# Will this change to a Trainium2 kernel pass its check?

The kernel runs 3 model parts in a row (retnet, hunyuan, clip) on the 8 cores of one Trainium2 chip. It is written with Tile and Bass and kept as a source tree under src/, which a build step joins into one file. The check builds it, runs it in the instruction-level simulator with the race detector on, and compares the outputs with a reference. The source before the change passes.

## The change

~~~diff
--- a/src/common/handover.py
+++ b/src/common/handover.py
@@ -2,9 +2,12 @@
 from src.common.names import BF, CORES, P
 def rows_to_all(block, rows, mine, slot, cols=slice(None), read=None):
     return block.broadcast(rows[:, :, cols], mine[:, cols], slot, read=read)
-def own_rows(block, own, mine, slot, run):
-    tiles, n = mine.shape[1], mine.shape[2]
-    return block.broadcast(own, mine, slot, rearrange="R (S j) t f -> S (t j) R f", sizes={"j": run, "t": tiles, "f": n})
+def own_rows(block, own, tiles, slot, run):
+    def build(me):
+        mine = slice(me.core * run, (me.core + 1) * run)
+        places = [own[t * run:(t + 1) * run, :] for t in range(len(tiles))]
+        return [move(ALL_ENGINES, [([x[mine, 0:own.shape[1]]], [me.dst(at, me.core)]) for x, at in zip(tiles, places)])]
+    block.send(slot, build, ALL_ENGINES, list(tiles), [own], popcount(ALL_ENGINES))
 def rows_to_dies(block, tokens, at, mine, slot, run):
     half = P // 2
     def build(me):
--- a/src/common/memory.py
+++ b/src/common/memory.py
@@ -15,7 +15,7 @@
 place("retnet", 160512, recv=24576, tail=24704)
 place("retnet", "retnet.sends", y=3072)
 place("hunyuan", "retnet.keep", w_o_a=16896, own=4096)
-place("hunyuan", "retnet.w_o", heads=8288, w_ck=2976, memx=4096, gap=512, hT=16896)
+place("hunyuan", "retnet.w_o", heads=8288, w_ck=2976, memx=4096, m2=512, hT=16896)
 place("hunyuan", "retnet.w_o", gathered=16896, part=5632)
 place("hunyuan", "hunyuan.part", w_o_b=14080, spare=1792)
 place("hunyuan", "hunyuan.w_mod01", xn=11264)
@@ -57,11 +57,11 @@
         h.w_mod01 h.w_qkv h.w_cv h.early h.m01 h.vectors""",
     "retnet rows": """
         fixed r.keep r.part r.rows r.small r.y r.w_down r.x1 r.recv r.tail
-        h.m01 h.xn h.w_qkv h.heads h.w_ck h.memx h.w_cv h.hT h.early h.vectors""",
+        h.m01 h.xn h.w_qkv h.heads h.w_ck h.memx h.m2 h.w_cv h.hT h.early h.vectors""",
     "hunyuan heads": """
-        fixed h.hT h.own h.heads h.w_ck h.memx h.m01 h.xn h.x h.w_qkv h.early h.w_mod2 h.w_cv h.kept_a h.kept_b h.vectors""",
+        fixed h.hT h.own h.heads h.w_ck h.memx h.m2 h.m01 h.xn h.x h.w_qkv h.early h.w_mod2 h.w_cv h.kept_a h.kept_b h.vectors""",
     "hunyuan attention": """
-        fixed h.w_o_a h.own h.heads h.w_ck h.memx h.m01 h.w_o_b h.pt h.mix h.w_co_b h.memT h.w_cv h.kept_a h.kept_b h.vectors""",
+        fixed h.w_o_a h.own h.heads h.w_ck h.memx h.m2 h.m01 h.w_o_b h.pt h.mix h.w_co_b h.memT h.w_cv h.kept_a h.kept_b h.vectors""",
     "hunyuan cross": "fixed h.w_o_a h.w_o_b h.w_cq h.w_co_a h.w_co_b h.cross h.second1 h.second2 h.x2tok h.kept_a h.kept_b h.vectors h.gathered",
     "hunyuan up": """
         fixed h.w_up h.gathered h.part h.w_down h.gate h.hid h.recv h.t4 h.xb h.u3 h.second2 h.x2tok h.kept_b h.vectors
@@ -93,7 +93,7 @@
         "sum_ps": "7",
     },
     "hunyuan": {
-        "cond": "5", "mod": "653", "heads": "7", "tp": "012", "qk": "34", "vv": "56", "tq": "7", "first_max": "012345012015",
+        "cond": "5", "mod": "603", "heads": "7", "tp": "012", "qk": "34", "vv": "56", "tq": "7", "first_max": "012345012015",
         "s": "01", "st": "24", "row": "7", "pv": "6", "memT": "01", "kv": "45", "kT": "6", "vectors": "6",
         "own": "12", "mixT": "3", "acc": "012", "cq": "01", "css": "2", "cs": "34730147", "ctp": "5", "cpv": "6", "m2T": "2",
         "co": "017", "mean": "3", "gate": "56", "var": "4", "bup": "7", "up": "012345", "x2": "67", "dn": "012345",
--- a/src/hunyuan/config.py
+++ b/src/hunyuan/config.py
@@ -24,7 +24,7 @@
     }
 AREA_OF = {
     "cond": "early", "b01": "early", "bqkv": "early", "sil": "early", "part01": "early",
-    "hrows": "early", "m01": "m01", "mod01": "m01", "own": "own", "memx": "memx", "memT": "memT", "w_ck": "w_ck", "w_cv": "w_cv",
+    "hrows": "early", "m01": "m01", "mod01": "m01", "m2": "m2", "own": "own", "memx": "memx", "memT": "memT", "w_ck": "w_ck", "w_cv": "w_cv",
     "vrows": "vectors", "bckv": "vectors",
     "Kall": "kept_a", "Vall": "kept_a", "mixg": "kept_a", "kc": "kept_a", "vc": "kept_a", "x1T": "kept_a",
     "x1b": "kept_a", "mixT": "kept_a", "qT": "heads", "kT": "heads", "V": "heads", "hT": "hT",
--- a/src/hunyuan/layer.py
+++ b/src/hunyuan/layer.py
@@ -1,9 +1,10 @@
 from src.common.exchange import numbered
-from src.common.names import ACT, BF, rows
+from src.common.handover import own_rows
+from src.common.names import ACT, BF
 from src.common.order import known_at_end, open_gate, run_words
 from src.common.planner import Cost, act, mm
 from src.hunyuan.attn import alloc_attention, alloc_mix, exp_scores, first_max, max_row, score_max, share_mix, weigh_values
-from src.hunyuan.config import D, E, H, HALF, HT, KT, M_TXT, NT, OWN, SL
+from src.hunyuan.config import D, E, H, HALF, HT, KT, M_TXT, NT, OWN, RUN, SL
 from src.hunyuan.cross import (
     add_b_co, alloc_cross, co_part, cq_group, cq_norm, cross_scores, cross_turn, cross_values, text_gain, text_kv,
     text_norm, text_share, text_turn, turn_mix2,
@@ -20,7 +21,7 @@
 from src.hunyuan.vectors import setup_constants, turn_head_vectors, turn_vectors
 STEPS = {
     "t": turn_tiles, "s": ln_stats, "a": ln_apply, "q": qkv_matmul, "n": qkv_norm, "k": qk_turn, "h": turn_head_vectors,
-    "part": lambda L, _: part_mod2(L), "mod": lambda L, i=345: share_mod2(L) if i == 2 else share_mod345(L), "e": first_max,
+    "own": lambda L: own_tokens(L), "part": lambda L, _: part_mod2(L), "mod": lambda L, i=345: share_mod2(L) if i == 2 else share_mod345(L), "e": first_max,
     "E": exp_scores, "V": weigh_values, "M": score_max, "R": max_row, "X": share_mix,
     "w": lambda L, bank, n: L.warm_pe(bank, n), "memT": text_turn,
     "kv": text_kv, "kn": text_norm, "vec": turn_vectors, "f": finish_mod, "base": residual_base, "mix": turn_mix,
@@ -29,16 +30,20 @@
     "cq": cq_group, "bco": add_b_co, "cn": cq_norm, "cs": cross_scores, "cT": cross_turn, "cv": cross_values,
     "load": load_ffn, "sg": split_gate, "mT": turn_mix2, "co": co_part,
 }
+def early_exchanges(L):
+    L.m2 = L.tile("m2", [128, 8, KT])
+    return [L.m2], ["m2", "m2_read"]
 def open_first(L):
-    L.m2 = L.tile("m2", [128, 8, KT])
     L.m345 = L.tile("m345", [128, 8, 3 * KT])
     L.Kall = L.tile("Kall", [128, 8, 2, M_TXT], BF)
     L.Vall = L.tile("Vall", [128, 8, 2, 2, E + 1], BF)
     L.mixg = [L.tile(f"mixg{hf}", [HALF, 8, SL], BF) for hf in range(2)]
-    L.own = L.tile("own", [OWN, 8, 256], BF)
-    L.xown = rows(L.own[:])
-    landing = [L.m2, L.m345, L.Kall, L.Vall, *L.mixg, L.own]
-    L.block = L.exchange.open(landing, ["m2", "m345", "own", "k", "v", "mix0", "mix1"], stream="ffn")
+    L.own = L.tile("own", [OWN, D], BF)
+    landing = [L.m345, L.Kall, L.Vall, *L.mixg, L.own]
+    L.block = L.exchange.open(landing, ["m345", "own", "k", "v", "mix0", "mix1"], reads=1, stream="ffn")
+def own_tokens(L):
+    own_rows(L.block, L.own[:], L.x, "own", RUN)
+    L.block.release("own")
 def prepare(L):
     alloc_qkv_phase(L)
     setup_constants(L)
--- a/src/hunyuan/mod.py
+++ b/src/hunyuan/mod.py
@@ -57,7 +57,9 @@
     L.part2 = L.tile("part2", [128, KT])
     mod_matvec(L, L.wm2, COLS[0:KT], L.part2[:])
 def share_mod2(L):
-    L.block.broadcast(L.m2[:], L.part2[:], "m2", repeat="R p t -> S p R t")
+    L.rows_block.broadcast(L.m2[:], L.part2[:], "m2", read="m2_read", repeat="R p t -> S p R t")
+def mod2_sent(L):
+    L.rows_block.wait_reads("m2_read", 1, [L.part2])
 def share_mod345(L):
     part = L.tile("part345", [128, 3 * KT])
     mod_matvec(L, L.wm345, COLS, part[:])
--- a/src/hunyuan/oproj.py
+++ b/src/hunyuan/oproj.py
@@ -9,7 +9,7 @@
     nc.vector.tensor_tensor(L.gb[:], L.modT[:, 0:KT], L.vecT[:, L.vcol["b_o"]:L.vcol["b_o"] + KT], ALU.mult)
     for m0, m1 in ((0, 6), (6, KT)):
         tp = L.bank("own", [128, 8, OWN], BF)
-        turn(nc, tp, [L.xown[:, 128 * m:128 * m + 128] for m in range(m0, m1)], L.ident)
+        turn(nc, tp, [L.own[:, 128 * m:128 * m + 128] for m in range(m0, m1)], L.ident)
         nc.vector.tensor_tensor(L.xpT[:, m0:m1, :], tp[:, 0:m1 - m0, :], each(L.gb[:, m0:m1], OWN), ALU.add)
 @scoped
 def turn_mix(L, hf):
--- a/src/hunyuan/plan.py
+++ b/src/hunyuan/plan.py
@@ -1,5 +1,5 @@
 ORDER_HEADS = """
-t01 D s2 a2 q0 Y4 s3 a3 n0 q1 Y5 stores t23 h n1 q2 k0 s4 a4 n2 q3 k1 s5 a5 n3 part2 w35 t45 own mod2 q4 k2 n4 q5 k3 n5
+t01 D s2 a2 q0 Y4 s3 a3 n0 q1 Y5 stores t23 h n1 q2 part2 mod2 k0 s4 a4 n2 q3 k1 s5 a5 n3 w35 t45 open q4 k2 n4 own q5 k3 n5
 e10 w63 k4 w62 k5
 """
 ORDER_ATTENTION = """
--- a/src/retnet/layer.py
+++ b/src/retnet/layer.py
@@ -53,11 +53,11 @@
     slots = [f"x1_{b}" for b in later] + numbered(part=NB) + [SENT] + slots
     L.ffn_block = L.exchange.open(landing, slots, stream="ffn")
     share_mix(L, NB - 1)
-def open_rows(L):
+def open_rows(L, landing, slots):
     L.ys = L.tile("ys", [P, NB, CW], BF)
     for b in range(NB):
         L.rows[b] = L.tile("rows", [P, CORES, CW], BF)
-    L.rows_block = L.exchange.open([*L.rows.values()], numbered(row=NB) + [SENT], stream="rows")
+    L.rows_block = L.exchange.open([*L.rows.values(), *landing], numbered(row=NB) + [SENT] + slots, stream="rows")
 def feed_forward(L, order):
     run_words(L, order, STEPS)
 
--- a/src/schedule.py
+++ b/src/schedule.py
@@ -3,14 +3,14 @@
 from src.hunyuan import layer as hunyuan
 from src.hunyuan import loads as hunyuan_loads
 from src.retnet import layer as retnet
-from src.common.handover import LeftOver, own_rows
+from src.common.handover import LeftOver
 from src.common.names import rows
 from src.common.order import known_at_end
 from src.clip.config import CHUNKS, Layer as Clip
 from src.clip.start import first_norm_rows
 from src.clip.vectors import spread_first_vectors
-from src.hunyuan.config import Layer as Hunyuan, RUN
-from src.hunyuan.mod import finish_mod01, matmuls_mod01, mod01_tiles, natural_log, share_mod01, silu_cond
+from src.hunyuan.config import Layer as Hunyuan
+from src.hunyuan.mod import finish_mod01, matmuls_mod01, mod01_tiles, mod2_sent, natural_log, share_mod01, silu_cond
 from src.hunyuan.qkv import alloc_heads, ln_apply, ln_stats
 from src.retnet.ffn import parts_sent, rows_sent, store_rows
 from src.retnet.plan import FFN_FIRST, FFN_LAST, FFN_SECOND, FFN_THIRD
@@ -36,7 +36,8 @@
     hunyuan_loads.prefetch_qkv(h, [r.x1r[b] for b in (1, 2, 3)])
     silu_cond(h)
     retnet.feed_forward(r, FFN_SECOND)
-    retnet.open_rows(r)
+    retnet.open_rows(r, *hunyuan.early_exchanges(h))
+    h.rows_block = r.rows_block
     alloc_heads(h)
     r.beside = matmuls_mod01(h)
     retnet.feed_forward(r, "X5 D0")
@@ -64,12 +65,12 @@
         hunyuan_loads.load_mod2(h, r.recv[5])
         for b in (3, 4, 5):
             store_rows(r, b)
-    def own(_):
+    def open_first(_):
         parts_sent(r)
+        rows_sent(r)
+        mod2_sent(h)
         hunyuan.open_first(h)
-        own_rows(h.block, h.own[:], r.ys[:], "own", RUN)
-        rows_sent(r)
-    hunyuan.heads(h, {"D": last_product, "Y": last_rows, "stores": last_stores, "own": own})
+    hunyuan.heads(h, {"D": last_product, "Y": last_rows, "stores": last_stores, "open": open_first})
 def hunyuan_to_clip(h, c):
     left = LeftOver(h.program, h.out)
     tokens = clip.token_tiles(c, hunyuan.D)
~~~

## Review

The diff moves m2 into the bytes of gap, opens its semaphore with the rows exchange, and changes the PSUM string of mod from 653 to 603. The hunks in src/common/memory.py name these places. Which banks do the other hunyuan tags hold?

~~~text
$ cat -n src/common/memory.py | sed -n '50,125p'
50	place("clip", "clip.tokens_bc", w_o=7680)
51	STAGES = {
52	    "retnet start": """
53	        fixed r.keep r.w_o r.w_up r.own_rows r.ga8 r.xown r.xr r.cs r.gap r.zero r.squares r.xT r.xall r.proj r.cycle r.attn""",
54	    "retnet attention": "fixed r.keep r.w_o r.w_up r.landing r.small r.sends r.w_down r.xall r.proj r.cycle r.attn",
55	    "retnet ffn": """
56	        fixed r.keep r.w_o r.w_up r.landing r.small r.sends r.w_down r.x1 r.recv r.tail
57	        h.w_mod01 h.w_qkv h.w_cv h.early h.m01 h.vectors""",
58	    "retnet rows": """
59	        fixed r.keep r.part r.rows r.small r.y r.w_down r.x1 r.recv r.tail
60	        h.m01 h.xn h.w_qkv h.heads h.w_ck h.memx h.w_cv h.hT h.early h.vectors""",
61	    "hunyuan heads": """
62	        fixed h.hT h.own h.heads h.w_ck h.memx h.m01 h.xn h.x h.w_qkv h.early h.w_mod2 h.w_cv h.kept_a h.kept_b h.vectors""",
63	    "hunyuan attention": """
64	        fixed h.w_o_a h.own h.heads h.w_ck h.memx h.m01 h.w_o_b h.pt h.mix h.w_co_b h.memT h.w_cv h.kept_a h.kept_b h.vectors""",
65	    "hunyuan cross": "fixed h.w_o_a h.w_o_b h.w_cq h.w_co_a h.w_co_b h.cross h.second1 h.second2 h.x2tok h.kept_a h.kept_b h.vectors h.gathered",
66	    "hunyuan up": """
67	        fixed h.w_up h.gathered h.part h.w_down h.gate h.hid h.recv h.t4 h.xb h.u3 h.second2 h.x2tok h.kept_b h.vectors
68	        h.o_a c.xn_a
69	        c.tokens_a c.w_qkv c.masks c.rows c.tokens_bc c.cols c.other c.w_o_first""",
70	    "hunyuan down": """
71	        fixed h.part_c h.gsl2 h.o_a h.o_b h.part h.w_down h.part_b h.hid h.recv h.t4 h.x2tok h.kept_b h.vectors
72	        c.h0 c.hid c.x c.mix c.own c.temp c.smask c.probs c.pt c.xn_a
73	        c.tokens_a c.w_qkv c.masks c.rows c.tokens_bc c.cols c.other c.w_o_first""",
74	    "clip start": """
75	        fixed h.o_a h.o_b c.xn c.tokens_a c.h0 c.hid c.x c.hm c.mix c.own c.cols c.other c.w_o_first c.w_qkv c.masks c.rows
76	        c.tokens_bc c.yall c.ha""",
77	    "clip": """
78	        fixed h.o_a h.o_b c.late c.ln c.h0 c.hid c.x c.hm c.mix c.own c.cols c.w_up c.w_down c.other c.smask c.pt c.probs
79	        c.y c.recv c.temp c.w_qkv c.masks c.rows c.w_o c.yall c.ha""",
80	}
81	def check(stage, names):
82	    full = {"r": "retnet", "h": "hunyuan", "c": "clip"}
83	    spans = [(*AREAS[".".join(full.get(part, part) for part in name.split("."))], name) for name in names.split()]
84	    spans.sort()
85	    for (at, size, name), (start, _, other) in zip(spans, [*spans[1:], (END, 0, "the end")]):
86	        assert at % 32 == 0 and at + size <= start, (stage, name, other)
87	for item in STAGES.items():
88	    check(*item)
89	BANKS = {
90	    "retnet": {
91	        "v_ps": "076000", "g_ps": "543226", "qk_ps": "212613", "st_ps": "27175724", "mix_ps": "045341", "mixT_ps": "534660",
92	        "o_ps": "175767", "x1_ps": "532323", "u_ps": "454545", "hidT_ps": "111113", "d_ps": "0270" + 4 * "0267" + "6734",
93	        "sum_ps": "7",
94	    },
95	    "hunyuan": {
96	        "cond": "5", "mod": "653", "heads": "7", "tp": "012", "qk": "34", "vv": "56", "tq": "7", "first_max": "012345012015",
97	        "s": "01", "st": "24", "row": "7", "pv": "6", "memT": "01", "kv": "45", "kT": "6", "vectors": "6",
98	        "own": "12", "mixT": "3", "acc": "012", "cq": "01", "css": "2", "cs": "34730147", "ctp": "5", "cpv": "6", "m2T": "2",
99	        "co": "017", "mean": "3", "gate": "56", "var": "4", "bup": "7", "up": "012345", "x2": "67", "dn": "012345",
100	    },
101	    "clip": {"t": "120", "mm": "345", "s": "67"},
102	}
~~~

The table gives tp banks 0, 1, 2, so mod in 603 would share bank 0 with tp, where 653 shared bank 5 with vv. The diff edits src/hunyuan/mod.py around line 57. How do the matvecs there take their bank, and which tile reads and writes belong to part2, m2 and finish_mod?

~~~text
$ cat -n src/hunyuan/mod.py | sed -n '1,80p'
1	from src.common.matmul import accumulate, product, split
2	from src.common.names import ACT, ALU, AX, BF
3	from src.common.order import scoped
4	from src.hunyuan.config import D, KT, SL
5	COLS = [slice(128 * j, 128 * j + 128) for j in range(3 * KT)]
6	@scoped
7	def silu_cond(L):
8	    nc = L.nc
9	    c = L.bank("cond", [128, 2])
10	    product(nc, c[:, 0:1], [(L.cond[0:1, 0:128], L.ones[0:1, 0:1])])
11	    product(nc, c[0:48, 1:2], [(L.cond[0:1, 128:SL], L.ones[0:1, 0:1])])
12	    t = L.tile("silt", [128, 2])
13	    L.sil = L.tile("sil", [128, 2, 2], BF)
14	    nc.vector.memset(t[:], 0.0)
15	    nc.scalar.activation(t[:, 0:1], c[:, 0:1], ACT.Tanh, scale=0.5)
16	    nc.scalar.activation(t[0:48, 1:2], c[0:48, 1:2], ACT.Tanh, scale=0.5)
17	    nc.vector.tensor_scalar(t[:], t[:], 0.5, 0.5, ALU.mult, ALU.add)
18	    nc.vector.tensor_tensor(t[:, 0:1], t[:, 0:1], c[:, 0:1], ALU.mult)
19	    nc.vector.tensor_tensor(t[0:48, 1:2], t[0:48, 1:2], c[0:48, 1:2], ALU.mult)
20	    split(nc, L.sil, t[:])
21	def natural_log(L):
22	    L.nc.scalar.preload_act_table_set("natural_log_exp_and_others")
23	def mod_matmuls(L, pieces, cols, part, at_once=None):
24	    nc, n = L.nc, len(cols)
25	    ps = L.bank("mod", [128, len(pieces) * n, 2])
26	    for k, rows in ((0, 128), (1, 48)):
27	        slots = [(ps[:, i * n + j, :], w[k][:, c], L.sil[0:rows, k, :], i + j + k == 0, k == 1)
28	                 for i, w in enumerate(pieces) for j, c in enumerate(cols)]
29	        step = at_once if at_once and k == 0 else len(slots)
30	        for at in range(0, len(slots), step):
31	            accumulate(nc, slots[at:at + step])
32	            if step < len(slots):
33	                yield
34	    nc.vector.tensor_reduce(part, ps[:], AX.X, ALU.add)
35	@scoped
36	def mod_matvec(L, pieces, cols, part):
37	    for _ in mod_matmuls(L, pieces, cols, part):
38	        pass
39	def mod_finish(L, every, dst, bias):
40	    nc = L.nc
41	    nc.vector.tensor_reduce(dst, every.rearrange("p r t -> p t r"), AX.X, ALU.add)
42	    nc.vector.tensor_tensor(dst, dst, bias, ALU.add)
43	def mod01_tiles(L):
44	    L.m01 = L.tile("m01", [128, 8, 2 * KT])
45	    L.part01 = L.tile("part01", [128, 2 * KT])
46	    L.mod01 = L.tile("mod01", [128, 2 * KT])
47	def matmuls_mod01(L):
48	    return mod_matmuls(L, L.wm01, [slice(t, D, KT) for t in range(KT)], L.part01[:], at_once=2)
49	def share_mod01(L, block, matmuls):
50	    for _ in matmuls:
51	        pass
52	    block.broadcast(L.m01[:], L.part01[:], "m01", repeat="R p t -> S p R t")
53	def finish_mod01(L):
54	    mod_finish(L, L.m01[:], L.mod01[:], L.b01[:].rearrange("p i t -> p (i t)"))
55	    L.nc.vector.tensor_scalar(L.mod01[:, KT:], L.mod01[:, KT:], 1.0, None, ALU.add)
56	def part_mod2(L):
57	    L.part2 = L.tile("part2", [128, KT])
58	    mod_matvec(L, L.wm2, COLS[0:KT], L.part2[:])
59	def share_mod2(L):
60	    L.block.broadcast(L.m2[:], L.part2[:], "m2", repeat="R p t -> S p R t")
61	def share_mod345(L):
62	    part = L.tile("part345", [128, 3 * KT])
63	    mod_matvec(L, L.wm345, COLS, part[:])
64	    L.block.broadcast(L.m345[:], part[:], "m345", repeat="R p t -> S p R t")
65	def finish_mod(L, i, n):
66	    every = L.m2[:] if i == 2 else L.m345[:, :, (i - 3) * KT:(i - 3 + n) * KT]
67	    at = slice((i - 2) * KT, (i - 2 + n) * KT)
68	    mod_finish(L, every, L.modT[:, at], L.vecT[:, at])
~~~

Each mod matvec takes one bank by tag, so the middle digit is likely the bank of part2, now 0; finish_mod reads m2 and share_mod2 sends part2. The diff edits src/schedule.py to open m2 with the rows block. In what order do alloc_heads, matmuls_mod01, the X5 D0 words, parts_sent, load_mod2 and rows_sent come, and which block carries m01?

~~~text
$ cat -n src/schedule.py | sed -n '18,97p'
18	    with program.tc.manual_schedule():
19	        program.consts.make()
20	        r = retnet.start(program, ins["retnet"], outs[0])
21	        retnet.attention(r)
22	        h = Hunyuan(program, ins["hunyuan"], outs[1])
23	        hunyuan_loads.prefetch(h)
24	        retnet.last_mix(r)
25	        retnet_to_hunyuan(r, h)
26	        hunyuan.attention(h)
27	        hunyuan.output(h)
28	        hunyuan.cross(h)
29	        c = Clip(program, ins["clip"], outs[2])
30	        hunyuan_to_clip(h, c)
31	        program.exchange.close()
32	def retnet_to_hunyuan(r, h):
33	    mod01_tiles(h)
34	    retnet.open_ffn(r, [h.m01], ["m01"])
35	    retnet.feed_forward(r, FFN_FIRST)
36	    hunyuan_loads.prefetch_qkv(h, [r.x1r[b] for b in (1, 2, 3)])
37	    silu_cond(h)
38	    retnet.feed_forward(r, FFN_SECOND)
39	    retnet.open_rows(r)
40	    alloc_heads(h)
41	    r.beside = matmuls_mod01(h)
42	    retnet.feed_forward(r, "X5 D0")
43	    share_mod01(h, r.ffn_block, r.beside)
44	    hunyuan_loads.prefetch_text(h, r.x1r[5])
45	    r.beside = ()
46	    retnet.feed_forward(r, FFN_THIRD)
47	    hunyuan.prepare(h)
48	    h.x = [rows(r.rows[b][:]) for b in sorted(r.rows)]
49	    finish_mod01(h)
50	    h.neghalf = r.neghalf
51	    for tt, (up, down) in enumerate(FFN_LAST):
52	        retnet.feed_forward(r, up)
53	        ln_stats(h, tt)
54	        ln_apply(h, tt)
55	        retnet.feed_forward(r, down)
56	    natural_log(h)
57	    for b in (0, 1, 2):
58	        store_rows(r, b)
59	    def last_product(_):
60	        retnet.feed_forward(r, "D5")
61	    def last_rows(_, b):
62	        retnet.feed_forward(r, f"Y{b}")
63	    def last_stores(_):
64	        hunyuan_loads.load_mod2(h, r.recv[5])
65	        for b in (3, 4, 5):
66	            store_rows(r, b)
67	    def own(_):
68	        parts_sent(r)
69	        hunyuan.open_first(h)
70	        own_rows(h.block, h.own[:], r.ys[:], "own", RUN)
71	        rows_sent(r)
72	    hunyuan.heads(h, {"D": last_product, "Y": last_rows, "stores": last_stores, "own": own})
73	def hunyuan_to_clip(h, c):
74	    left = LeftOver(h.program, h.out)
75	    tokens = clip.token_tiles(c, hunyuan.D)
76	    def open_last():
77	        landing, slots = clip.early_exchanges(c)
78	        landing += [*c.tokens.values(), left.rows]
79	        hunyuan.open_last(h, landing, [f"rows{t}" for t in tokens] + slots + [left.slot])
80	        c.first_block = h.block
81	    hunyuan.second_norm(h, open_last)
82	    left.mine = [o[:] for o in h.o]
83	    clip_loads.prefetch(c)
84	    known_at_end(h.nc, [h.rall, h.x2tok, h.cAll[1]])
85	    def first_chunk():
86	        clip.prepare(c)
87	        spread_first_vectors(c)
88	        for _ in first_norm_rows(c, CHUNKS[0]):
89	            pass
90	    hunyuan.down(h, tokens, first_chunk)
91	    products = hunyuan.last_products(h, c.bank)
92	    sums = hunyuan.last_sums(h, tokens, {3: ("rows", "b"), 4: ("rows", "c")}, 7.0, c.bank)
93	    clip.both_layers(c, {("rows", "a"): 2.0}, products, sums, left)
~~~

The schedule showed that the rows block opens before matmuls_mod01 and that m01 travels on ffn_block; h.x is the list of retnet row tiles, so the new own_rows reads h.x instead of r.ys. The diff calls exchange.open with a reads argument and block.send, release and wait_reads. How does src/common/exchange.py count reads, receive slots and semaphores?

~~~text
$ cat -n src/common/exchange.py | sed -n '1,80p'
1	from contextlib import ExitStack
2	from src.common.arms import ARMS, Me, popcount
3	from src.common.names import CHIP, CORES, ENG
4	def numbered(**counts):
5	    return [f"{name}{i}" for name, n in counts.items() for i in range(n)]
6	class Exchange:
7	    RING = 44
8	    def __init__(self, tc):
9	        self.tc, self.block, self.unsettled = tc, None, []
10	    def open_first(self, landing, slot):
11	        return self.open(landing, numbered(unused=self.RING - 1) + [slot])
12	    def open(self, landing, slots, reads=0, settle=True, **how):
13	        self.close(settle)
14	        stack = ExitStack()
15	        assert len(slots) + reads <= self.RING, "the ring is too small"
16	        landing = [t[:] for t in landing]
17	        cc = stack.enter_context(self.tc.collective(replica_groups=CHIP, shared_outs=landing, sems=len(slots) + reads, **how))
18	        self.block = Block(self.tc, cc, stack, slots)
19	        return self.block
20	    def close(self, settle=True):
21	        if self.block is not None:
22	            self.unsettled.append(self.block)
23	            if settle:
24	                self.settle()
25	            self.block.stack.close()
26	            self.block = None
27	    def settle(self):
28	        for block in self.unsettled:
29	            block.settle(0)
30	        self.unsettled = []
31	class Block:
32	    def __init__(self, tc, cc, stack, slots):
33	        self.tc, self.cc, self.stack = tc, cc, stack
34	        self.slot = dict(zip(slots, cc.sems))
35	        self.reads = list(cc.sems[len(slots):])
36	        self.reading = []
37	    def broadcast(self, dst, src, slot, read=None, **pattern):
38	        cc, pattern = self.cc, pattern or {"repeat": "R p f -> S p R f"}
39	        local = None if read is None else self.slot[read]
40	        inc = cc.remote_dma_broadcast_einops(dst, src, remote_sem=self.slot[slot], local_sem=local, **pattern)
41	        cc.wait_inc(self.slot[slot], inc, acquire=[dst])
42	        return cc.last_trigger
43	    def wait_reads(self, slot, count, sources):
44	        inc = count * self.tc.nc.gpsimd.remote_dma_broadcast_local_sem_inc
45	        self.cc.wait_inc(self.slot[slot], inc, acquire_for_writing=[t[:] for t in sources], block_collective=True)
46	    def send(self, slot, build, mask, sources, landing, increments, receivers=range(CORES)):
47	        self.settle(len(self.reads) - 1)
48	        arrived, read = self.slot[slot], self.reads[0]
49	        self.reads.append(self.reads.pop(0))
50	        for arm in self.tc.SwitchCoreId([ENG.Pool], n=ARMS):
51	            me = Me(arm, arrived)
52	            self.cc.remote_dma_fused(build(me), local_sem=read)
53	            if len(receivers) < CORES and me.core in receivers:
54	                self.cc.wait_inc(arrived, increments, acquire=landing)
55	        self.reading.append((slot, read, popcount(mask), sources))
56	        if len(receivers) == CORES:
57	            self.cc.wait_inc(arrived, increments, acquire=landing)
58	    def settle(self, left):
59	        while len(self.reading) > left:
60	            _, read, count, sources = self.reading.pop(0)
61	            self.cc.wait_inc(read, count, acquire_for_writing=sources, block_collective=True)
62	    def release(self, slot):
63	        while any(pending[0] == slot for pending in self.reading):
64	            self.settle(len(self.reading) - 1)
~~~

The diff hands the tiles of h.x to the new own_rows in src/common/handover.py, which uses move, ALL_ENGINES and popcount. Does that file import these names?

~~~text
$ cat -n src/common/handover.py | sed -n '1,50p'
1	from src.common.arms import ALL_ENGINES, CROSS_DIE, DIE, OWN_DIE, move, popcount
2	from src.common.names import BF, CORES, P
3	def rows_to_all(block, rows, mine, slot, cols=slice(None), read=None):
4	    return block.broadcast(rows[:, :, cols], mine[:, cols], slot, read=read)
5	def own_rows(block, own, mine, slot, run):
6	    tiles, n = mine.shape[1], mine.shape[2]
7	    return block.broadcast(own, mine, slot, rearrange="R (S j) t f -> S (t j) R f", sizes={"j": run, "t": tiles, "f": n})
8	def rows_to_dies(block, tokens, at, mine, slot, run):
9	    half = P // 2
10	    def build(me):
11	        def pieces(die):
12	            cores = range(die * DIE, die * DIE + DIE)
13	            for i in range(half // run):
14	                src = mine[(2 * i + die) * run:(2 * i + die + 1) * run, :]
15	                dst = tokens[at + i * run:at + (i + 1) * run, me.core, :]
16	                yield [src], [me.dst(dst, core) for core in cores]
17	        return [move(OWN_DIE, list(pieces(me.die))), move(CROSS_DIE, list(pieces(1 - me.die)))]
18	    landing = tokens[at:at + half, :, :]
19	    increments = DIE * popcount(ALL_ENGINES)
20	    block.send(slot, build, ALL_ENGINES, [mine], [landing], increments)
21	def rows_to_rank0(block, places, sources, landing, slot):
22	    groups = CROSS_DIE & 0x00FF, CROSS_DIE & 0xFF00
23	    def build(me):
24	        pieces = [([src], [me.dst(dst, 0)]) for src, dst in places(me)]
25	        return [move(CROSS_DIE, pieces)] if len(pieces) == 1 else [move(m, [p]) for m, p in zip(groups, pieces, strict=True)]
26	    block.send(slot, build, CROSS_DIE, sources, landing, CORES * popcount(CROSS_DIE), receivers=[0])
27	class LeftOver:
28	    slot, mine = "left_over", ()
29	    def __init__(self, program, out):
30	        self.program, self.out = program, out
31	        tiles, width = out.shape[0] // P, out.shape[1] // CORES
32	        self.rows = program.nc.dram_tensor("left_over_rows", [tiles, P, CORES, width], BF)[:, :, :, :]
33	    def send(self, block, t):
34	        src = self.mine[t]
35	        rows_to_rank0(block, lambda me: [(src, self.rows[t, :, me.core, :])], [src], [self.rows], self.slot)
36	    def store(self):
37	        out = self.out.rearrange("(t p) n -> t p n", p=P)
38	        store(self.program, self.program.nc.sync, out, self.rows.rearrange("t p c n -> t p (c n)"))
39	def store(program, queue, out, rows):
40	    queue.dma_start(out=out, in_=rows, cond=program.rank(queue) == 0)
~~~

In src/common/exchange.py send puts an arrival wait and a read record in place, and open closes the earlier block and, with settle left True, settles it; in src/common/handover.py move and popcount are imported. The diff's m2 takes gap bytes inside retnet.w_o. Which lines still name m2, gap, the placed w_o, xown, w_mod2 or part2?

~~~text
$ grep -rnE '\bm2\b|"m2|[.]gap\b|\bgap=|[.]xown|[.]w_o\b|"w_o"|w_mod2|part2\b|own_rows|open_rows|rows_sent|parts_sent|SENT\b' src
src/retnet/config.py:18:        "w_o": (None, EVERY),
src/retnet/config.py:28:SENT = "sent"
src/retnet/config.py:30:    "own_rows": "own_rows", "ga8": "ga8", "xown": "xown", "xr": "xr", "cos_rows": "cs", "sin_rows": "cs", "gap": "gap",
src/retnet/config.py:43:        super().__init__(program, "retnet", ins, out, AREA_OF, ROTATING, ("w_o", "w_up", "w_down"))
src/retnet/startup.py:33:        totals = L.xown[:, LATER_W - 2 * LATER:].bitcast(F32)
src/retnet/startup.py:71:        out, gain = L.xown[:, piece(b)].bitcast(BF).rearrange("p (j t) -> p j t", t=P), each(L.cols[:, 0:NJ], P)
src/retnet/startup.py:105:            ("moved", at["own"], [L.cols]), ("moved", at["own", NB - 1], [L.xown]), ("moved", at["rope", 1], L.turn),
src/retnet/layer.py:6:from src.retnet.config import CW, EARLY, H, Layer, NB, NE, NJ, SENT
src/retnet/layer.py:24:    L.wo = Tiled(ins["w_o"], standing("wo", L.areas["w_o"]), inner=NE)
src/retnet/layer.py:32:    L.sent_xt = block.broadcast(L.xall[:], L.xown[:], "xT")
src/retnet/layer.py:53:    slots = [f"x1_{b}" for b in later] + numbered(part=NB) + [SENT] + slots
src/retnet/layer.py:56:def open_rows(L):
src/retnet/layer.py:60:    L.rows_block = L.exchange.open([*L.rows.values()], numbered(row=NB) + [SENT], stream="rows")
src/retnet/tables.py:10:    L.gap = L.tile("gap", [P, T])
src/retnet/tables.py:11:    nc.gpsimd.iota(L.gap[:], pattern=[[1, T]], base=0, channel_multiplier=-1,
src/retnet/tables.py:13:    nc.gpsimd.tensor_scalar_max(L.gap[:], L.gap[:], 0.0)
src/retnet/tables.py:17:    nc.scalar.activation(L.fade[:], L.gap[:], ACT.Exp, scale=L.ld)
src/retnet/ffn.py:5:from src.retnet.config import CW, D, DV, KD, NB, NE, NJ, SENT
src/retnet/ffn.py:24:    L.ffn_block.broadcast(L.recv[b][:], L.part[b][:], f"part{b}", read=SENT, **to_owners)
src/retnet/ffn.py:25:def parts_sent(L):
src/retnet/ffn.py:26:    L.ffn_block.wait_reads(SENT, NB, L.part.values())
src/retnet/ffn.py:41:    rows_to_all(L.rows_block, L.rows[b], L.ys[:, b, :], f"row{b}", read=SENT)
src/retnet/ffn.py:42:def rows_sent(L):
src/retnet/ffn.py:43:    L.rows_block.wait_reads(SENT, NB, [L.ys])
src/retnet/loads.py:17:    L.own = L.tile("own_rows", [1, 2 * CW + 2], BF)
src/retnet/loads.py:23:    L.xown = L.tile("xown", [P, LATER_W], U16)
src/retnet/loads.py:56:    L.stream.later(L.wo.loads("w_o") + L.wup.loads("w_up") + L.wdn.loads("w_down"), behind=L.sent_xt)
src/hunyuan/cross.py:112:    m2 = L.mix2[:].rearrange("p h e -> p (h e)")
src/hunyuan/cross.py:113:    tp = L.bank("m2T", [128, 8, OWN], BF)
src/hunyuan/cross.py:114:    turn(nc, tp, [m2[:, 128 * m:128 * m + 128] for m in range(m0, m1)], L.ident)
src/hunyuan/config.py:42:PLACED = "w_o_a w_o_b w_mod01 w_mod2 w_mod345 w_qkv w_cq w_co_a w_co_b w_up w_down o_a o_b"
src/hunyuan/layer.py:13:    move_gate, parts_sent, prepare_up, residual_rows, send_part, split_gate, up_first, up_second,
src/hunyuan/layer.py:33:    L.m2 = L.tile("m2", [128, 8, KT])
src/hunyuan/layer.py:39:    L.xown = rows(L.own[:])
src/hunyuan/layer.py:40:    landing = [L.m2, L.m345, L.Kall, L.Vall, *L.mixg, L.own]
src/hunyuan/layer.py:41:    L.block = L.exchange.open(landing, ["m2", "m345", "own", "k", "v", "mix0", "mix1"], stream="ffn")
src/hunyuan/layer.py:114:    parts_sent(L, 0)
src/hunyuan/layer.py:132:    parts_sent(L, 1)
src/hunyuan/plan.py:2:t01 D s2 a2 q0 Y4 s3 a3 n0 q1 Y5 stores t23 h n1 q2 k0 s4 a4 n2 q3 k1 s5 a5 n3 part2 w35 t45 own mod2 q4 k2 n4 q5 k3 n5
src/hunyuan/mod.py:57:    L.part2 = L.tile("part2", [128, KT])
(75 lines in all)
~~~

The exchange code showed that send lists its sources for a later read wait, but those lines did not show the free order of h.x. The diff places part2 and mod2 between q2 and k0 and fills own later, after n4. What tiles and banks do turn, q, n and k hold in src/hunyuan/qkv.py?

~~~text
$ cat -n src/hunyuan/qkv.py | sed -n '1,80p'
1	from src.common.matmul import accumulate, product, turn
2	from src.common.names import ACT, ALU, BF, each
3	from src.common.norm import row_moments, rsqrt_ln, rsqrt_pow
4	from src.common.order import scoped
5	from src.hunyuan.attn import first_max
6	from src.hunyuan.config import D, E, EPS, KT, NT, SL, T
7	@scoped
8	def ln_stats(L, tt):
9	    nc = L.nc
10	    st = L.st[tt] = L.scratch("lnst", [128, 27])
11	    row_moments(nc, L.x[tt][:, 0:D], st[:], st[:, 24:26], chunks=4)
12	    if tt == NT - 1:
13	        rsqrt_ln(nc, st[:, 26:27], st[:, 25:26], 1.0, L.eps)
14	    else:
15	        nc.vector.tensor_scalar(st[:, 25:26], st[:, 25:26], EPS, None, ALU.add)
16	        rsqrt_pow(nc, st[:, 26:27], st[:, 25:26], L.neghalf[:])
17	@scoped
18	def ln_apply(L, tt):
19	    st = L.st[tt]
20	    L.xn[tt] = L.scratch("xh", [128, D], BF)
21	    L.nc.vector.tensor_scalar(L.xn[tt][:], L.x[tt][:, 0:D], st[:, 24:25], st[:, 26:27], ALU.subtract, ALU.mult)
22	@scoped
23	def turn_tiles(L, *tts):
24	    nc = L.nc
25	    xhs, t0, n = [L.xn[tt] for tt in tts], tts[0], len(tts)
26	    for g, act in ((0, False), (4, True), (8, False)):
27	        k = min(4, KT - g)
28	        tp = L.bank("tp", [128, 1024], BF)
29	        tpv = tp[:, 0:4 * 128 * n].rearrange("p (k c) -> p k c", c=128 * n)
30	        for kk in range(k):
31	            turn(nc, tpv[:, kk, :].rearrange("p (i c) -> p i c", i=n), [xh[:, g + kk::KT] for xh in xhs], L.ident)
32	        for kk in range(k):
33	            kt = g + kk
34	            dst = L.hT[:, kt, 128 * t0:128 * (t0 + n)]
35	            sc, sh = L.mod01[:, KT + kt:KT + kt + 1], L.mod01[:, kt:kt + 1]
36	            if act:
37	                nc.scalar.activation(dst, tpv[:, kk, :], ACT.Identity, bias=sh, scale=sc)
38	            else:
39	                nc.vector.tensor_scalar(dst, tpv[:, kk, :], sc, sh, ALU.mult, ALU.add)
40	@scoped
41	def qkv_matmul(L, tt):
42	    nc = L.nc
43	    qk, vv = L.bank("qk", [128, 2, SL]), L.bank("vv", [128, SL])
44	    for kt in range(KT):
45	        lhs = L.hT[:, kt, 128 * tt:128 * tt + 128]
46	        for i in range(2):
47	            accumulate(nc, [(qk[:, i, :], lhs, L.wqkv[i].row(kt), i == 0 and kt == 0, kt == KT - 1)])
48	        product(nc, vv[:], [(lhs, L.wqkv[2].row(kt))], opens=kt == 0, closes=kt == KT - 1)
49	    L.acc[tt] = qk, vv
50	@scoped
51	def qkv_norm(L, tt):
52	    nc = L.nc
53	    qk, vv = L.acc[tt]
54	    z = L.scratch("z", [128, 4, E])
55	    bias = L.bqkv[:].rearrange("p (a e) -> p a e", e=E)
56	    nc.vector.tensor_tensor(z[:], qk[:].rearrange("p a (h e) -> p (a h) e", e=E), bias[:, 0:4, :], ALU.add)
57	    nc.vector.tensor_tensor(L.V[:, tt, :, 0:E], vv[:].rearrange("p (a e) -> p a e", e=E), bias[:, 4:6, :], ALU.add)
58	    last = tt == NT - 1
59	    L.qn[tt] = rms_heads(L, z[:], L.scratch("zn", [128, 4, E], BF)[:], nc.vector if last else None, (lambda: first_max(L, 0, 0)) if last else None)
60	@scoped
61	def qk_turn(L, tt):
62	    nc, qn = L.nc, L.qn[tt]
63	    tq = L.bank("tq", [128, 4, 128], BF)
64	    turn(nc, tq, [qn[:, i, :] for i in range(4)], L.ident)
65	    cols = slice(128 * tt, 128 * tt + 128)
66	    nc.scalar.copy(L.qT[0:E, :, cols], tq[0:E, 0:2, :])
67	    nc.scalar.activation(L.kT[0:E, :, cols], tq[0:E, 2:4, :], ACT.Copy, scale=L.gk[:, 0:1])
68	def rms_heads(L, z, zn, engine=None, meanwhile=None):
69	    nc = L.nc
70	    rows, n = z.shape[0], z.shape[1]
71	    ss = L.scratch("ss", [128, 4])[0:rows, 0:n]
72	    for i in range(n):
73	        sq = L.scratch("sq", [128, E], BF)[0:rows, :]
74	        nc.scalar.activation(sq, z[:, i, :], ACT.Square, accum_out=ss[:, i:i + 1])
75	    rsqrt_ln(nc, ss, ss, 1.0 / E, L.eps)
76	    if meanwhile is not None:
77	        meanwhile()
78	    (engine or nc.gpsimd).tensor_tensor(zn, z, each(ss, E), ALU.mult)
79	    return zn
80	def alloc_heads(L):
~~~

The grep stopped at 40 of 75 lines and did not show src/hunyuan/config.py's m2 keys; src/hunyuan/qkv.py showed tp read inside turn_tiles, while qk and vv wait for qkv_norm. The diff puts m2 in retnet.w_o and reads r.rows later. Where do retnet.rows, h.x, kept_a, own, w_o, recv and gap lie?

~~~text
$ cat -n src/common/memory.py | sed -n '1,50p'
1	END = 212832
2	AREAS = {"fixed": (0, 512)}
3	def place(layer, on, **sizes):
4	    at = AREAS[on][0] if isinstance(on, str) else on
5	    for name, size in sizes.items():
6	        AREAS[name if "." in name else f"{layer}.{name}"] = at, size
7	        at += size
8	place("retnet", 512, keep=20960)
9	place("retnet", 21504, w_o=16384, w_up=16384, landing=49152, small=2112, sends=5728, xts=24672, proj=56320, cycle=8192, attn=12288)
10	place("retnet", "retnet.landing", own_rows=1344, ga8=704, xown=22528, xr=16384, cs=3072, gap=3072, zero=1024, squares=1024)
11	place("retnet", "retnet.landing", part=24576, rows=24576)
12	place("retnet", "retnet.xts", xT=12288, xall=12384)
13	place("retnet", "retnet.xts", w_down=12288)
14	place("retnet", "retnet.proj", **{"hunyuan.w_mod01": 11264}, x1=4096)
15	place("retnet", 160512, recv=24576, tail=24704)
16	place("retnet", "retnet.sends", y=3072)
17	place("hunyuan", "retnet.keep", w_o_a=16896, own=4096)
18	place("hunyuan", "retnet.w_o", heads=8288, w_ck=2976, memx=4096, gap=512, hT=16896)
19	place("hunyuan", "retnet.w_o", gathered=16896, part=5632)
20	place("hunyuan", "hunyuan.part", w_o_b=14080, spare=1792)
21	place("hunyuan", "hunyuan.w_mod01", xn=11264)
22	place("hunyuan", "retnet.rows", x=24576)
23	place("hunyuan", "retnet.xall", w_qkv=11616)
24	place("hunyuan", "retnet.small", work=24640, middle=16896, text=13824, kept_a=32800, kept_b=18464, vectors=2784)
25	place("hunyuan", "hunyuan.work", lead=8288, pt=13824, mix=2112)
26	place("hunyuan", "retnet.w_down", w_mod2=8288)
27	place("hunyuan", "hunyuan.work", cross=24640)
28	place("hunyuan", "hunyuan.work", t4=2816, gap_t4=4352, xb=10688, u3=4608)
29	place("hunyuan", "hunyuan.text", memT=4096, gap_x1=2240, w_cv=3392, early=1920, m01=1024)
30	place("hunyuan", "hunyuan.text", second1=5184, second2=5888, gap_tok=640, x2tok=2112)
31	place("hunyuan", "retnet.landing", w_cq=30976, w_co_a=16896)
32	place("hunyuan", "hunyuan.middle", w_co_b=14080)
33	place("hunyuan", "hunyuan.w_o_a", w_up=16896)
34	place("hunyuan", "hunyuan.middle", w_mod345=16896)
35	place("hunyuan", "hunyuan.w_cq", w_down=16896, gate=5632, hid=9216, recv=16896)
36	place("hunyuan", "hunyuan.gate", part_b=5632)
37	place("hunyuan", 8192, part_c=5632, gsl2=704)
38	place("clip", "hunyuan.own", tokens_a=2816, **{"hunyuan.o_a": 1280})
39	place("clip", "hunyuan.recv", xn=5120)
40	place("clip", "hunyuan.w_up", late=15744, **{"hunyuan.o_b": 1152})
41	place("clip", "hunyuan.gathered", h0=6400, hid=6400, x=3200)
42	place("clip", "hunyuan.part", hm=6400, mix=2048, own=5120, temp=512)
43	place("clip", "hunyuan.spare", cols=1792)
44	place("clip", "hunyuan.w_down", w_up=25600, w_down=25600, gap_t4=768, smask=10240, probs=11008, other=7680)
45	place("clip", 135168, w_o_first=7680, pt=4096, recv=9600)
46	place("clip", "clip.recv", xn_a=2560)
47	place("clip", "clip.w_o_first", y=7680)
48	place("clip", "clip.tokens_a", ln=2816)
49	place("clip", "hunyuan.kept_a", w_qkv=20480, masks=2560, rows=960, tokens_bc=7680, yall=15360, ha=6400)
50	place("clip", "clip.tokens_bc", w_o=7680)
~~~

The diff's tiles, banks and sends depend on helpers named by the lines above: L.tile, L.bank, scoped, move and Me.dst. The printed qkv lines did not show when a bank or tile is given back. Which files define them, and how do the remaining users of xown, L.own and x in the hunyuan part look?

~~~text
$ grep -rnE 'def (tile|bank|scratch|scoped|move|dst|popcount|alloc_\w+|load_mod2|warm_pe|prefetch\w*|heads|attention)\b|L[.]xown|L[.]own\b|L[.]x\b|h[.]x\b|SEMS|RING' src
src/retnet/startup.py:33:        totals = L.xown[:, LATER_W - 2 * LATER:].bitcast(F32)
src/retnet/startup.py:65:        cells = [(L.own[:, (k // NJ) * CW + k % NJ:(k // NJ + 1) * CW:NJ], L.ident[0:1, 0:1]) for k in range(n)]
src/retnet/startup.py:66:        cells.append((L.ones[0:1, :], L.own[:, 2 * CW:2 * CW + 1]))
src/retnet/startup.py:71:        out, gain = L.xown[:, piece(b)].bitcast(BF).rearrange("p (j t) -> p j t", t=P), each(L.cols[:, 0:NJ], P)
src/retnet/startup.py:105:            ("moved", at["own"], [L.cols]), ("moved", at["own", NB - 1], [L.xown]), ("moved", at["rope", 1], L.turn),
src/retnet/startup.py:107:            ("filled", len(rooms.jobs), [L.ident, L.ones, L.zero, L.ga8, L.own, *L.cs]),
src/retnet/layer.py:32:    L.sent_xt = block.broadcast(L.xall[:], L.xown[:], "xT")
src/retnet/layer.py:40:def attention(L):
src/retnet/loads.py:17:    L.own = L.tile("own_rows", [1, 2 * CW + 2], BF)
src/retnet/loads.py:23:    L.xown = L.tile("xown", [P, LATER_W], U16)
src/retnet/loads.py:39:            "gm": lambda: (L.own[:, CW:n], ins["g_m"][:].unsqueeze(0)),
src/retnet/loads.py:40:            "ld": lambda: (L.own[:, n:n + 1], ins["log_decay"][:].unsqueeze(0)),
src/retnet/loads.py:49:        (L.own[:, 0:CW], L.ins["g_a"][mine].unsqueeze(0)),
src/hunyuan/cross.py:42:def alloc_cross(L):
src/hunyuan/config.py:47:    def warm_pe(self, bank, n):
src/hunyuan/layer.py:38:    L.own = L.tile("own", [OWN, 8, 256], BF)
src/hunyuan/layer.py:39:    L.xown = rows(L.own[:])
src/hunyuan/layer.py:40:    landing = [L.m2, L.m345, L.Kall, L.Vall, *L.mixg, L.own]
src/hunyuan/layer.py:45:def heads(L, more):
src/hunyuan/layer.py:48:def attention(L):
src/hunyuan/attn.py:6:def alloc_attention(L):
src/hunyuan/attn.py:8:def alloc_mix(L):
src/hunyuan/ffn.py:24:def alloc_ffn(L):
src/hunyuan/loads.py:35:def prefetch(L):
src/hunyuan/loads.py:38:def prefetch_qkv(L, arrivals):
src/hunyuan/loads.py:43:def prefetch_text(L, arrived):
src/hunyuan/loads.py:61:def load_mod2(L, seen):
src/hunyuan/qkv.py:11:    row_moments(nc, L.x[tt][:, 0:D], st[:], st[:, 24:26], chunks=4)
src/hunyuan/qkv.py:21:    L.nc.vector.tensor_scalar(L.xn[tt][:], L.x[tt][:, 0:D], st[:, 24:25], st[:, 26:27], ALU.subtract, ALU.mult)
src/hunyuan/qkv.py:80:def alloc_heads(L):
src/hunyuan/qkv.py:89:def alloc_qkv_phase(L):
src/hunyuan/oproj.py:12:        turn(nc, tp, [L.xown[:, 128 * m:128 * m + 128] for m in range(m0, m1)], L.ident)
src/schedule.py:48:    h.x = [rows(r.rows[b][:]) for b in sorted(r.rows)]
src/common/arena.py:18:    def bank(self, name, shape, dtype, b):
src/common/arena.py:53:    def tile(self, name, shape, dtype, at=None):
src/common/stream.py:15:    RING = 30
src/common/stream.py:19:        self.ring = [tc.alloc_semaphore(f"stream{i}") for i in range(self.RING)]
src/common/stream.py:27:        assert len(keys) <= self.RING, keys
src/common/order.py:22:def scoped(fn):
src/common/memory.py:62:        fixed h.hT h.own h.heads h.w_ck h.memx h.m01 h.xn h.x h.w_qkv h.early h.w_mod2 h.w_cv h.kept_a h.kept_b h.vectors""",
(58 lines in all)
~~~

The area table puts m2 at 36864 to 37376, between memx and hT; r.rows and h.x are both 78848 to 103424, under w_cq and w_co_a. The new own_rows reads h.x later than ln_apply did. In the printed hunyuan folder, where are w_cq and w_co_a loaded, and does src/hunyuan/layer.py use the rows name it no longer imports?

~~~text
$ grep -rnE '\brows\(|\bw?_?w_c[qo]|wcq|wco|load_|prefetch|part2|RUN\b|AREA_OF|ORDER_|def (heads|attention|prepare|alloc_)|[.]free|release' src/hunyuan
src/hunyuan/cross.py:42:def alloc_cross(L):
src/hunyuan/cross.py:63:                slots.append((acc[0:m, i, :], L.wcq.row(kt)[:, c0:c0 + m], L.x1b[:, kt, :], i == 0 and kt == 0, kt == KT - 1))
src/hunyuan/cross.py:126:                w = L.wco.row(kt)[:, 128 * (g + mm):128 * (g + mm) + 128]
src/hunyuan/config.py:14:RUN = 16
src/hunyuan/config.py:25:AREA_OF = {
src/hunyuan/config.py:42:PLACED = "w_o_a w_o_b w_mod01 w_mod2 w_mod345 w_qkv w_cq w_co_a w_co_b w_up w_down o_a o_b"
src/hunyuan/config.py:45:        super().__init__(program, "hunyuan", ins, out, AREA_OF, ROTATING, PLACED.split())
src/hunyuan/layer.py:15:from src.hunyuan.loads import load_attention, load_cross, load_down, load_ffn
src/hunyuan/layer.py:18:from src.hunyuan.plan import ORDER_ATTENTION, ORDER_CROSS, ORDER_HEADS, ORDER_OUTPUT
src/hunyuan/layer.py:30:    "load": load_ffn, "sg": split_gate, "mT": turn_mix2, "co": co_part,
src/hunyuan/layer.py:39:    L.xown = rows(L.own[:])
src/hunyuan/layer.py:42:def prepare(L):
src/hunyuan/layer.py:45:def heads(L, more):
src/hunyuan/layer.py:47:    run_words(L, ORDER_HEADS, STEPS | more)
src/hunyuan/layer.py:48:def attention(L):
src/hunyuan/layer.py:55:    load_attention(L)
src/hunyuan/layer.py:57:        run_words(L, ORDER_ATTENTION, STEPS)
src/hunyuan/layer.py:59:    load_cross(L)
src/hunyuan/layer.py:60:    L.nc.scalar.preload_act_table_set("natural_log_exp_and_others")
src/hunyuan/layer.py:65:    run_words(L, ORDER_OUTPUT, STEPS)
src/hunyuan/layer.py:79:    run_words(L, ORDER_CROSS, STEPS)
src/hunyuan/layer.py:89:    load_down(L)
src/hunyuan/layer.py:92:    L.nc.scalar.preload_act_table(ACT.Gelu_apprx_tanh)
src/hunyuan/layer.py:111:    L.nc.scalar.preload_act_table_set("exp_and_others")
src/hunyuan/attn.py:5:from src.hunyuan.config import E, NT, RUN, SL, T
src/hunyuan/attn.py:6:def alloc_attention(L):
src/hunyuan/attn.py:8:def alloc_mix(L):
src/hunyuan/attn.py:49:                      rearrange="R (S j) t f -> S (t j) R f", sizes={"j": RUN, "t": 3})
src/hunyuan/plan.py:1:ORDER_HEADS = """
src/hunyuan/plan.py:2:t01 D s2 a2 q0 Y4 s3 a3 n0 q1 Y5 stores t23 h n1 q2 k0 s4 a4 n2 q3 k1 s5 a5 n3 part2 w35 t45 own mod2 q4 k2 n4 q5 k3 n5
src/hunyuan/plan.py:5:ORDER_ATTENTION = """
src/hunyuan/plan.py:9:ORDER_OUTPUT = "kv0 kn0 kv1 kn1 w73 mod w72 gain w73 share vec f21 base mix0 w76 mix1 gate o0 o1 o2"
src/hunyuan/plan.py:10:ORDER_CROSS = """
src/hunyuan/mod.py:22:    L.nc.scalar.preload_act_table_set("natural_log_exp_and_others")
src/hunyuan/mod.py:57:    L.part2 = L.tile("part2", [128, KT])
src/hunyuan/mod.py:58:    mod_matvec(L, L.wm2, COLS[0:KT], L.part2[:])
src/hunyuan/mod.py:60:    L.block.broadcast(L.m2[:], L.part2[:], "m2", repeat="R p t -> S p R t")
src/hunyuan/ffn.py:7:from src.hunyuan.config import D, HALF, HT, KT, NT, OWN, RUN, SL
src/hunyuan/ffn.py:24:def alloc_ffn(L):
src/hunyuan/ffn.py:29:def prepare_up(L):
(55 lines in all)
~~~

The grep showed rows called in src/hunyuan/layer.py at line 39 alone, which the diff removes, and load_attention and load_cross called at lines 55 and 59, below heads. The area gathered starts at w_o with 16896 bytes, so it covers m2, and f21 in ORDER_OUTPUT reads m2 by finish_mod. Is the exchange holding gathered opened after that word?

~~~text
$ cat -n src/hunyuan/layer.py | sed -n '42,100p'
42	def prepare(L):
43	    alloc_qkv_phase(L)
44	    setup_constants(L)
45	def heads(L, more):
46	    alloc_attention(L)
47	    run_words(L, ORDER_HEADS, STEPS | more)
48	def attention(L):
49	    nc = L.nc
50	    L.kc = L.tile("kc", [128, 2, M_TXT], BF)
51	    L.vc = L.tile("vc", [128, 2, 2, E + 1], BF)
52	    nc.gpsimd.memset(L.vc[:, :, :, E:E + 1], 1.0)
53	    nc.gpsimd.memset(L.kc[64:128, :, :], 0.0)
54	    alloc_mix(L)
55	    load_attention(L)
56	    with nc.named_scope("self_attention"):
57	        run_words(L, ORDER_ATTENTION, STEPS)
58	def output(L):
59	    load_cross(L)
60	    L.nc.scalar.preload_act_table_set("natural_log_exp_and_others")
61	    L.xpT = L.tile("xpT", [128, KT, OWN])
62	    L.x1T = L.tile("x1T", [128, KT, OWN])
63	    L.x1b = L.tile("x1b", [128, KT, OWN], BF)
64	    L.mixT = L.tile("mixT", [128, KT, OWN], BF)
65	    run_words(L, ORDER_OUTPUT, STEPS)
66	def open_second(L):
67	    L.rstd = L.tile("rstd", [128, OWN])
68	    L.qc = L.tile("qc", [E, H, OWN], BF)
69	    L.cT = L.tile("cT", [128, 2, KT, HALF], BF)
70	    L.x2rows = L.tile("x2rows", [OWN, D], BF)
71	    L.rall = L.tile("rall", [128, 8, OWN])
72	    L.x2tok = L.tile("x2tok", [128, NT, SL], BF)
73	    L.cAll = [L.tile("cAll", [128, 8, KT, HALF], BF) for _ in range(2)]
74	    L.block = L.exchange.open([*L.cAll, L.rall, L.x2tok], numbered(c=3) + ["rall", "x2"])
75	def cross(L):
76	    open_second(L)
77	    L.x2T = L.xpT
78	    alloc_cross(L)
79	    run_words(L, ORDER_CROSS, STEPS)
80	def second_norm(L, open_next):
81	    centre(L)
82	    for i, (k0, k1) in enumerate(((0, 3), (3, KT))):
83	        L.block.broadcast(L.cAll[0][:, :, k0:k1, :], L.cT[:, 0, k0:k1, :], f"c{i}", repeat="R p m t -> S p R m t")
84	    for g in (0, 4, 8):
85	        gate_rows(L, g)
86	    deviation(L)
87	    L.block.broadcast(L.rall[:], L.rstd[:], "rall", repeat="R p t -> S p R t")
88	    L.block.broadcast(L.cAll[1][:], L.cT[:, 1, :, :], "c2", repeat="R p m t -> S p R m t")
89	    load_down(L)
90	    L.second = L.block
91	    open_next()
92	    L.nc.scalar.preload_act_table(ACT.Gelu_apprx_tanh)
93	    alloc_ffn(L)
94	    L.warm_pe(6, 4)
95	    prepare_up(L)
96	    own_gate(L)
97	    up_first(L, lambda: residual_rows(L))
98	def open_last(L, landing, slots):
99	    L.recv = [L.tile("recv", [128, 8, SL], BF) for _ in range(NT)]
100	    L.block = L.exchange.open([*L.recv, *landing], numbered(part=NT, sent=HALVES) + slots, reads=NT, stream="last")
~~~

The qkv lines hold bank 5 for q2 from qkv_matmul to qkv_norm, and t23 uses banks 0, 1 and 2 inside turn_tiles; the diff's part2 then takes bank 0. The grep pointed to bank at line 18 and tile at line 53 of src/common/arena.py. How does that file release the former holder of a bank or of overlapping bytes?

~~~text
$ cat -n src/common/arena.py | sed -n '1,80p'
1	from src.common.memory import AREAS, BANKS, END
2	from src.common.names import F32
3	BANK = 2048
4	def size_of(shape, dtype):
5	    size = 4 if dtype == F32 else 2
6	    for n in shape[1:]:
7	        size *= n
8	    return -(-size // 32) * 32
9	class Arena:
10	    def __init__(self, tc, stack):
11	        self.sbuf = stack.enter_context(tc.sbuf_pool(name="arena", bufs=1))
12	        self.psum = stack.enter_context(tc.psum_pool(name="banks", bufs=1))
13	        self.serial = 0
14	    def at(self, name, shape, dtype, offset):
15	        assert offset + size_of(shape, dtype) <= END, name
16	        self.serial += 1
17	        return self.sbuf.tile(shape, dtype, name=f"{name}_{self.serial}", offset=offset)
18	    def bank(self, name, shape, dtype, b):
19	        self.serial += 1
20	        return self.psum.tile(shape, dtype, name=f"{name}_{self.serial}", offset=BANK * b)
21	class Banks:
22	    def __init__(self, arena, layer):
23	        self.arena, self.plan = arena, BANKS[layer]
24	        self.taken = dict.fromkeys(self.plan, 0)
25	    def __call__(self, name, shape, dtype=F32):
26	        k, self.taken[name] = self.taken[name], self.taken[name] + 1
27	        return self.arena.bank(name, shape, dtype, int(self.plan[name][k % len(self.plan[name])]))
28	class GivenBanks(Banks):
29	    given = ()
30	    def __call__(self, name, shape, dtype=F32):
31	        b, *self.given = self.given
32	        assert str(b) in self.plan[name], name
33	        return self.arena.bank(name, shape, dtype, b)
34	class Ring:
35	    def __init__(self, arena, name, first, size, n, shape, dtype):
36	        self.arena, self.name, self.first, self.size, self.n = arena, name, first, size, n
37	        self.shape, self.dtype, self.turn = shape, dtype, 0
38	    def next(self, shape=None, dtype=None):
39	        shape, dtype = shape or self.shape, dtype or self.dtype
40	        assert size_of(shape, dtype) <= self.size, self.name
41	        k, self.turn = self.turn, (self.turn + 1) % self.n
42	        return self.arena.at(self.name, shape, dtype, self.first + k * self.size)
43	class Area:
44	    def __init__(self, arena, name):
45	        self.arena, self.name = arena, name
46	        self.start, self.size = AREAS[name]
47	        self.used, self.rings = 0, {}
48	    def take(self, name, size, at=None):
49	        if at is None:
50	            at, self.used = self.used, self.used + size
51	        assert at + size <= self.size, (self.name, name, at, size, self.size)
52	        return self.start + at
53	    def tile(self, name, shape, dtype, at=None):
54	        return self.arena.at(name, shape, dtype, self.take(name, size_of(shape, dtype), at))
55	    def ring(self, name, shape, dtype, n, at=None, room=None):
56	        size = room or size_of(shape, dtype)
57	        return Ring(self.arena, name, self.take(name, n * size, at), size, n, shape, dtype)
58	    def turn(self, name, shape, dtype, n=2, room=None):
59	        if name not in self.rings:
60	            self.rings[name] = self.ring(name, shape, dtype, n, room=room)
61	        return self.rings[name].next(shape, dtype)
~~~

The layer lines showed that open_second, with the next exchange, is called in cross, after ORDER_OUTPUT and its f21; src/common/arena.py gives a bank or byte range by fixed offset and does not look for a former holder. The library's treatment of the rows block after closing, and the area of part2, stay open. Does the changed kernel run to its end with correct outputs?

## Verdict

1. The change opens m2 with the rows block, moves part2 and mod2 to just after q2, and fills own from h.x by a local send in place of a broadcast of r.ys.
2. PSUM: at the new place q2 still holds vv bank 5 until n2 (src/hunyuan/qkv.py:43,53; plan.py:2), so bank 5 would likely have blocked. Bank 0 belongs to tp, whose t23 tiles are read inside turn_tiles before q2; t45 comes later. The digits are taken in order (arena.py:26), mod01 keeping 6.
3. SBUF: m2 lies at 36864 to 37376 (21504+8288+2976+4096), between memx and hT. gathered overlaps it, but open_second follows ORDER_OUTPUT with f21 (layer.py:65,76).
4. Under the name L.x, the grep showed ln_stats and ln_apply as the old readers in the hunyuan part. The new send lists h.x as sources, and release waits for the reads (exchange.py:55-64). The w_cq and w_co_a areas overlap h.x; load_attention is called in attention and load_cross in output, both after heads.
5. Counts: one sender per core, so popcount(ALL_ENGINES) likely fits, as DIE times it does for rows_to_dies; src/common/arms.py was not read. m2_read and sent are separate slots, so their waits do not mix.
6. Values: own row t*16+j still gets token core*16+j of tile t; the sole hunyuan reader of xown is oproj.py:12, changed too.
7. Open: the library's semaphore ring and stream rules, the area of part2, and the last reader of retnet's w_o before open_rows. They weigh most, but m01 is already sent on ffn_block after open_rows closes it (schedule.py:39-43), so a pass is likeliest.

Forecast: passes.

## The check

~~~text
tile_stack_retnet_hunyuan_clip_b.py: 50 modules, 3106 lines
Relative error of output 0 in the simulator: 4.580e-03
Relative error of output 1 in the simulator: 5.367e-03
Relative error of output 2 in the simulator: 6.751e-03
1 passed
~~~

## What the pass rests on

The verdict's run passed with three relative errors below 0.007. In the printed lines the order rests on bank 0 for part2, as q2 keeps vv in bank 5 until n2. src/common/arena.py makes each bank a psum tile at a fixed offset. Where does the library decide when a former tile there is released?

~~~text
$ grep -rnE 'tile slot|last_use|release_after|overlap|def release|auto_release' lib/concourse
(library or docs, not printed)
~~~

The earlier arena lines showed no release at all, so the release rule sits elsewhere. The scoped decorator, which the grep placed at src/common/order.py line 22, wraps part_mod2's mod_matvec as well as qkv_matmul and qkv_norm. What does src/common/order.py hold around run_words, scoped and known_at_end, and does scoped give tiles back?

~~~text
$ grep -rnE . src/common/order.py
1:from concourse import mybir
2:def after(tc, later, earlier, reason):
3:    info = mybir.DependencyInfo(mybir.DependencyClass.Sync, mybir.DependencyReason.DATA)
4:    tc.add_manual_dep(later.ins, earlier.ins.name, info, reason=reason)
5:def beside(tc, later, earlier, reason):
6:    tc.declare_no_dep(later.ins, earlier.ins, reason=reason)
7:def seen_by(engine, tiles):
8:    return engine.keepalive_nop([engine.lower_ap(t[:]) for t in tiles])
9:def known_at_end(nc, tiles):
10:    seen_by(nc.sync, tiles)
11:def open_gate(gate, tile, engine):
12:    engine.keepalive_nop([engine.lower_ap(tile)]).then_inc(gate, 1)
13:def run_words(layer, order, steps):
14:    for word in order.split():
15:        name = word.rstrip("0123456789")
16:        steps[name](layer, *map(int, word[len(name):]))
17:def chain(*steps):
18:    def all_of_them(layer, *at):
19:        for step in steps:
20:            step(layer, *at)
21:    return all_of_them
22:def scoped(fn):
23:    def run(layer, *args, **kw):
24:        tag = fn.__name__ + "_".join(str(a) for a in args if isinstance(a, (int, str)))
25:        with layer.nc.named_scope(tag):
26:            return fn(layer, *args, **kw)
27:    return run
~~~

src/common/order.py showed that scoped only opens a named scope, and the library grep pointed to tile_rust.pyi line 174 for a release method, without its rule. The bank question is still open for part2. What do the pages of the documentation say on the release of a tile whose slot a later tile takes?

~~~text
$ grep -rnE '[Rr]eleas.*(tile|slot)|tile.*[Rr]eleas|[Dd]eadlock|offset=' docs
(library or docs, not printed)
~~~

The documentation page 02-tile.md, lines 48 and 206, showed that the first write of a tile placed with offset= is held back until tiles written before it on those bytes were used for the last time, and that, on an engine whose order a manual_schedule region fixes, the build stops at an instruction in need of a pool slot that none but a later one on that engine gives back. src/hunyuan/qkv.py:53-57 and src/hunyuan/mod.py:34 put the vv read of n2 and the reduction of part2 on the vector engine. Does bank 5 for part2 close that cycle?

The second digit of mod puts part2's product in PSUM bank 0, while q2's vv stays in bank 5 until n2 reads it. With bank 5, the first matmul of part2 waits for the release of that vv tile. nc.vector.tensor_tensor of n2 frees it, but the part2 reduction, nc.vector.tensor_reduce in mod_matmuls, stands earlier on the same engine and needs those matmuls. Tile's scheduler should find this cycle at the build and report a deadlock waiting for a tile slot in the banks pool, before any core runs.

~~~diff
--- a/src/common/memory.py
+++ b/src/common/memory.py
@@ -93,7 +93,7 @@
         "sum_ps": "7",
     },
     "hunyuan": {
-        "cond": "5", "mod": "603", "heads": "7", "tp": "012", "qk": "34", "vv": "56", "tq": "7", "first_max": "012345012015",
+        "cond": "5", "mod": "653", "heads": "7", "tp": "012", "qk": "34", "vv": "56", "tq": "7", "first_max": "012345012015",
         "s": "01", "st": "24", "row": "7", "pv": "6", "memT": "01", "kv": "45", "kT": "6", "vectors": "6",
         "own": "12", "mixT": "3", "acc": "012", "cq": "01", "css": "2", "cs": "34730147", "ctp": "5", "cpv": "6", "m2T": "2",
         "co": "017", "mean": "3", "gate": "56", "var": "4", "bup": "7", "up": "012345", "x2": "67", "dn": "012345",
~~~

deadlock: the build should stop in Tile's scheduler with a message that speaks of waiting for a tile slot, likely naming the mod tile or the vv tile of bank 5, and no core should run.

~~~text
tile_stack_retnet_hunyuan_clip_b.py: 50 modules, 3106 lines
E   concourse.bass_interp.DeadlockException: Deadlock detected!
E   Tile mod_389_2536 (needed by I-2537, InstMatmult from src/common/matmul.py:11) is waiting for a slot of tag 'offset=10240 bytes=2048 bufs=1 align_bytes=32' of pool 'banks' (bufs=1); all of that tag's slots are held by vv_387_2500.
E   Tile w_o_456_3156 (needed by I-3170, InstDMACopy from src/common/stream.py:67) is waiting for a slot of tag 'offset=512 bytes=5632 bufs=1 align_bytes=32' of pool 'arena' (bufs=1); live tiles on the bytes of that tag's free slots: neghalf_6_113.
E   If the tiles on a line above must be live at the same time, raise bufs= for their tag or give some of them another tag.
E   If tiles on the same bytes must be live at the same time, give one of them other bytes, for example with offset= or a larger ring window.
Core 0 deadlocked waiting for tile slot mod_389_2536 (space=PSUM, bytes=262144, tag=Some("offset=10240 bytes=2048 bufs=1 align_bytes=32_banks_98")) in I-2537
Core 0 deadlocked waiting for tile slot w_o_456_3156 (space=SB, bytes=720896, tag=Some("offset=512 bytes=5632 bufs=1 align_bytes=32_arena_95")) in I-3170
(cores stuck: [0]; every core's waits and its program are in check.log)
1 failed
~~~

## Why

In the changed ORDER_HEADS, part2 stands between q2 and n2, while q2's vv tile in PSUM bank 5 is read by qkv_norm in n2. The string 603 in src/common/memory.py gives part2's mod tile bank 0, whose tp tile from t23 is read inside turn_tiles, ahead of part2. With 653, part2's matmuls need bank 5, and its tensor_reduce, which needs them, stands ahead of n2's vv read on the vector engine. The run that restored 653 alone bears this out: Tile's scheduler stopped the build, mod_389_2536 waiting at offset 10240, bank 5, held by vv_387_2500. The runs do not isolate m2's place, the local send or m2_read.

In these versions, part2 held where its bank's previous tile was last read before part2 in the written order, and failed where that read, in n2, came after.

Read before the verdict: src/common/memory.py:50-125, src/hunyuan/mod.py:1-80, src/schedule.py:18-97, src/common/exchange.py:1-80, src/common/handover.py:1-50, src/hunyuan/qkv.py:1-80, src/common/memory.py:1-50, src/hunyuan/layer.py:42-100, src/common/arena.py:1-80.
